# Will this change to a Trainium2 kernel pass its check?

The kernel runs 3 model parts in a row (pe, gru, lumina) on the 8 cores of one Trainium2 chip. It is written with Tile and Bass and kept as a source tree under src/, which a build step joins into one file. The check builds it, runs it in the instruction-level simulator with the race detector on, and compares the outputs with a reference. The source before the change passes.

## The change

~~~diff
--- a/src/common/sections.py
+++ b/src/common/sections.py
@@ -2,10 +2,10 @@
 def trunk(k, name):
     return k.tc.tile_critical(name=name)
 @contextmanager
-def passage(k, name, uses, rows=()):
+def passage(k, name, uses, rows=(), sends=()):
     fin = k.tc.alloc_semaphore(f"fin_{name}")
     lines = (k.pe, k.act, k.dve, k.pool)
-    done = {(fin, len(lines)): k.sb.whole(uses)}
+    done = {(fin, len(lines)): [*k.sb.whole(uses), *(r.buf[:, :, :] for r in sends)]}
     done |= {(r.got, 1): [r.buf[:, :, :]] for r in rows}
     with k.tc.tile_critical(name=name, done=done):
         yield
--- a/src/schedule.py
+++ b/src/schedule.py
@@ -20,7 +20,7 @@
         angles = lumina.Angles(k)
         g, late, early = gru.run(k, entry, [lambda: None, lambda: lumina.prefetch_late(k)])
         x = enter.norm_and_send(k, g, late)
-    with passage(k, "project", plan.PROJECT_USE, (y0, y1)):
+    with passage(k, "project", plan.PROJECT_USE, (y0,), (y1,)):
         ones = enter.blank(k)
         wide, narrow = mlp.rows(k, y)
         k.pe.after(k.dve, narrow)
@@ -32,11 +32,11 @@
         y1.send(k, 64, 32, sb.g_y1[0:32, 1], (k.act, late[1]))
         y1.send(k, 0, 64, sb.g_y1[0:64, 0], (k.act, early()[1]))
         y0.arrived(k, k.sp)
+    y0.store(k, k.outs[0], 10, 0)
+    with passage(k, "heads", plan.HEADS_USE, (y1,)):
+        lumina.weigh_heads(k, turns, v)
         y1.arrived(k, k.sp)
-    y0.store(k, k.outs[0], 10, 0)
     y1.store(k, k.outs[1], 6, 0)
-    with passage(k, "heads", plan.HEADS_USE):
-        lumina.weigh_heads(k, turns, v)
     with passage(k, "middle", plan.MIDDLE_USE):
         x2 = lumina.middle(k, x)
         warm(k, banks.of("warm_wo2"), 12)
~~~

## Review

Nothing has been printed yet apart from the change, which moves the wait y1.arrived from the project passage to the heads passage. What does src/schedule.py hold around the project, heads and middle passages, and in which order do they stand?

~~~text
$ cat -n src/schedule.py | sed -n '1,75p'
1	from concourse import mybir
2	from src.common import banks, tables
3	from src.common.results import Rows
4	from src.common.sections import passage, trunk
5	from src.common.warm import warm
6	from src.gru import layer as gru
7	from src.lumina import enter, plan
8	from src.lumina import layer as lumina
9	from src.lumina import mlp as mlp_of_lumina
10	from src.pe import layer as pe
11	from src.pe import mlp
12	def run(k):
13	    with k.tc.manual_schedule(engines={mybir.EngineType.SP}):
14	        stages(k)
15	def stages(k):
16	    sb = k.sb
17	    y0, y1, y2 = Rows(k, "y0", 160, 1024), Rows(k, "y1", 96, 768), Rows(k, "y2", 32, 1536)
18	    with trunk(k, "trunk"):
19	        y, entry = pe.run(k)
20	        angles = lumina.Angles(k)
21	        g, late, early = gru.run(k, entry, [lambda: None, lambda: lumina.prefetch_late(k)])
22	        x = enter.norm_and_send(k, g, late)
23	    with passage(k, "project", plan.PROJECT_USE, (y0, y1)):
24	        ones = enter.blank(k)
25	        wide, narrow = mlp.rows(k, y)
26	        k.pe.after(k.dve, narrow)
27	        angles.make(k)
28	        k.x.arrived(k.pool, enter.NALL[1])
29	        y0.send(k, 0, 128, sb.pe_y0n[:, 0], (k.act, wide))
30	        y0.send(k, 128, 32, sb.pe_y0n[0:32, 1], (k.dve, narrow))
31	        turns, v = lumina.project_heads(k, angles.mark, ones)
32	        y1.send(k, 64, 32, sb.g_y1[0:32, 1], (k.act, late[1]))
33	        y1.send(k, 0, 64, sb.g_y1[0:64, 0], (k.act, early()[1]))
34	        y0.arrived(k, k.sp)
35	        y1.arrived(k, k.sp)
36	    y0.store(k, k.outs[0], 10, 0)
37	    y1.store(k, k.outs[1], 6, 0)
38	    with passage(k, "heads", plan.HEADS_USE):
39	        lumina.weigh_heads(k, turns, v)
40	    with passage(k, "middle", plan.MIDDLE_USE):
41	        x2 = lumina.middle(k, x)
42	        warm(k, banks.of("warm_wo2"), 12)
43	        tables.use(k, tables.SILU)
44	    with passage(k, "tail", plan.TAIL_USE, (y2,)):
45	        mlp_of_lumina.run(k, x2, lambda cols, ready: y2.send(k, 0, 32, sb.l_yn[:, cols], ready, cols=cols))
46	        k.x.departed(k.pool, k.x.sent)
47	        y2.arrived(k, k.sp)
48	    y2.store(k, k.outs[2], 2, 0)
~~~

The lines show that project sends y0 and y1 and waits for both on k.sp before the change, and that heads follows after the two stores. How does Rows in src/common/results.py allocate buf and got, send, wait and store?

~~~text
$ cat -n src/common/results.py | sed -n '1,70p'
1	from src.common.names import BF, CORES
2	RUN = 2048
3	class Rows:
4	    def __init__(self, k, name, rows, width):
5	        self.name, self.pieces = name, []
6	        self.buf = k.nc.dram_tensor(f"rows_{name}", [CORES, rows, width], BF)
7	        self.got = k.tc.alloc_semaphore(f"got_{name}")
8	    def send(self, k, at, n, src, *ready, cols=slice(None)):
9	        key = f"{self.name}_{at}_{cols.start or 0}"
10	        for line, mark in ready:
11	            k.pool.after(line, mark)
12	        k.x.send(key, self.buf[:, at : at + n, cols], src, repeat="R p f -> S R p f")
13	        self.pieces.append(key)
14	    def arrived(self, k, line):
15	        for key in self.pieces:
16	            k.x.arrived(line, key)
17	        line.e.clobber_nop([line.e.lower_ap(self.buf[:, :, :])])
18	        line.e.nop().then_inc(self.got, 1)
19	    def store(self, k, out, blocks, first):
20	        n = CORES * 16
21	        dst = out[first * n : (first + blocks) * n, :].rearrange("(i c b) d -> i c (b d)", c=CORES, b=16)
22	        src = self.buf[:, 16 * first : 16 * (first + blocks), :].rearrange("c (i b) d -> i c (b d)", b=16)
23	        for i in range(blocks):
24	            k.nc.sync.dma_start(out=dst[i], in_=src[i], cond=k.pid < 1, max_dma_last_dim=RUN)
~~~

The schedule lines did not show how a passage maps its completion counts to tiles, which is the function whose signature the change extends with sends. What does src/common/sections.py do on entry and at the end of a passage?

~~~text
$ cat -n src/common/sections.py | sed -n '1,40p'
1	from contextlib import contextmanager
2	def trunk(k, name):
3	    return k.tc.tile_critical(name=name)
4	@contextmanager
5	def passage(k, name, uses, rows=()):
6	    fin = k.tc.alloc_semaphore(f"fin_{name}")
7	    lines = (k.pe, k.act, k.dve, k.pool)
8	    done = {(fin, len(lines)): k.sb.whole(uses)}
9	    done |= {(r.got, 1): [r.buf[:, :, :]] for r in rows}
10	    with k.tc.tile_critical(name=name, done=done):
11	        yield
12	        for line in lines:
13	            line.after(line, line.n)
14	            line.e.nop().then_inc(fin, 1)
~~~

Rows keeps pieces, sends through k.x, and arrived waits k.x.arrived for each piece, clobbers the whole buf on the line and increments got; sections.py ties fin at count 4 to the whole uses and got at 1 to buf. Where is the class behind k.x, and who calls arrived, departed, send or fin?

~~~text
$ grep -rnE '\.x\.|k\.x|class |arrived|departed|passage\(|tile_critical|alloc_semaphore|clear' src
src/main.py:11:class Kern:
src/pe/norm.py:5:class Norm:
src/pe/output.py:27:        k.x.arrived(k.pe, f"mix{j}")
src/pe/layer.py:10:class Loads:
src/pe/layer.py:42:    k.x.arrived(k.sp, "mix2")
src/pe/layer.py:60:        k.x.departed(line, k.x.sent)
src/pe/project.py:29:class Chunks:
src/pe/attention.py:9:class State:
src/pe/attention.py:65:        k.x.scatter(f"mix{j}", sb.pe_mixall[:, :, own : own + each], sb.pe_mix[:, :, own : own + each])
src/gru/layer.py:16:class Entry:
src/gru/steps.py:8:class Steps:
src/schedule.py:23:    with passage(k, "project", plan.PROJECT_USE, (y0, y1)):
src/schedule.py:28:        k.x.arrived(k.pool, enter.NALL[1])
src/schedule.py:34:        y0.arrived(k, k.sp)
src/schedule.py:35:        y1.arrived(k, k.sp)
src/schedule.py:38:    with passage(k, "heads", plan.HEADS_USE):
src/schedule.py:40:    with passage(k, "middle", plan.MIDDLE_USE):
src/schedule.py:44:    with passage(k, "tail", plan.TAIL_USE, (y2,)):
src/schedule.py:46:        k.x.departed(k.pool, k.x.sent)
src/schedule.py:47:        y2.arrived(k, k.sp)
src/common/arena.py:16:class Arena:
src/common/sections.py:3:    return k.tc.tile_critical(name=name)
src/common/sections.py:5:def passage(k, name, uses, rows=()):
src/common/sections.py:6:    fin = k.tc.alloc_semaphore(f"fin_{name}")
src/common/sections.py:10:    with k.tc.tile_critical(name=name, done=done):
src/common/lines.py:1:class Line:
src/common/lines.py:4:        self.sem = tc.alloc_semaphore(f"line_{name}")
src/common/lines.py:19:class Batch:
src/common/lines.py:21:        self.name, self.sem, self.n = name, tc.alloc_semaphore(f"batch_{name}"), 0
src/common/stream.py:2:class Stream:
src/common/stream.py:5:        self.sems = [tc.alloc_semaphore(f"stream_{i}") for i in range(LANES)]
src/common/results.py:3:class Rows:
src/common/results.py:7:        self.got = k.tc.alloc_semaphore(f"got_{name}")
src/common/results.py:12:        k.x.send(key, self.buf[:, at : at + n, cols], src, repeat="R p f -> S R p f")
src/common/results.py:14:    def arrived(self, k, line):
src/common/results.py:16:            k.x.arrived(line, key)
src/common/rope.py:2:class Tables:
src/common/rope.py:25:class Turn:
src/common/exchange.py:1:class Exchange:
src/common/exchange.py:4:        self.left, self.sent = tc.alloc_semaphore("exchange_left"), 0
(58 lines in all)
~~~

The class is Exchange in src/common/exchange.py, and departed is called in src/pe/layer.py line 60 and src/schedule.py line 46, while the 58-line list was cut at 40. How does Exchange count departures and arrivals, and on which semaphores?

~~~text
$ cat -n src/common/exchange.py | sed -n '1,60p'
1	class Exchange:
2	    def __init__(self, tc, nc):
3	        self.tc, self.nc = tc, nc
4	        self.left, self.sent = tc.alloc_semaphore("exchange_left"), 0
5	        self.came = {}
6	    def send(self, key, dst, src, behind=None, **pattern):
7	        if behind:
8	            self.arrived(*behind)
9	        sem = self.tc.alloc_semaphore(f"came_{key}")
10	        self.nc.gpsimd.remote_dma_broadcast_einops(dst, src, sem, self.left, **pattern)
11	        self.sent += self.nc.gpsimd.remote_dma_broadcast_local_sem_inc
12	        self.came[key] = (sem, 16)
13	        return self.sent
14	    def gather(self, key, dst, src, behind=None):
15	        return self.send(key, dst, src, behind, repeat="R p f -> S p R f")
16	    def scatter(self, key, dst, src, behind=None):
17	        return self.send(key, dst, src, behind, rearrange="R p S f -> S p R f")
18	    def arrived(self, line, key):
19	        sem, value = self.came[key]
20	        if line.seen.get(key, 0) < value:
21	            line.e.wait_ge(sem, value)
22	            line.seen[key] = value
23	    def departed(self, line, sent):
24	        if line.seen.get("left", 0) < sent:
25	            line.e.wait_ge(self.left, sent)
26	            line.seen["left"] = sent
~~~

Exchange gives each key its own came semaphore waited to 16, while departures share exchange_left. Open hazards are later users of the bytes of g_y1 while the y1 sends are in flight, the order of rows_y1 across two passages, fin counts, and SP blocking. Which pages under docs speak of tile_critical, of done and of asynchronous sends that outlive a section?

~~~text
$ grep -rnE 'tile_critical|done=|clobber_nop|outlive' docs
(library or docs, not printed)
~~~

The search pointed to docs/trainium-docs/programming-models/02-tile.md lines 118 to 180 for the rules of sections with done. What do those lines demand of listed tensors, entry waits, left-out tensors and sends that remain in flight?

~~~text
$ cat -n docs/trainium-docs/programming-models/02-tile.md | sed -n '112,186p'
(library or docs, not printed)
~~~

The 02-tile.md lines ask the kernel to list in done= only values at which the tiles are really finished, and, where a transfer's semaphore is left out of done=, to have the section's own code wait for that transfer. These rules leave the bytes of the sent source to the kernel, since fin at 4 counts only the engines PE, ACT, DVE and Pool. Open: bytes of g_y1 in SBUF after project. Where are g_y1 and the arena around it placed and used?

~~~text
$ grep -rnE 'g_y1|PROJECT_USE|HEADS_USE|MIDDLE_USE|TAIL_USE|def whole|g_\w+"' src
src/pe/output.py:47:        sb.k_eps[:, 0:1], BANKS_NORM, sb.pe_h2[:, :, :], lambda i: vectors.col(k, "pe_g_m", i), lambda i: vectors.col(k, "pe_b_m", i), idle,
src/gru/layer.py:29:    late = output.rows(k, g, 4, 2, banks.of("rows1_late")[0], [(k.dve, g.mul_n[5])], sb.g_y1[:, 1])
src/gru/layer.py:30:    return g, late, lambda: output.rows(k, g, 0, 4, banks.of("rows1_early")[0], [(k.act, k.act.n)], sb.g_y1[:, 0])
src/gru/plan.py:6:    ("g_w_in", W0, (P, 6, 2304), BF, "down", "gru"),
src/gru/plan.py:7:    ("g_w_back", W0 + 27648, (P, 6, 2304), BF, "down", "gru"),
src/gru/plan.py:8:    ("g_w_o", W0 + 55296, (P, 6, 768), BF, "down", "l_wo"),
src/gru/plan.py:9:    ("g_h", G0, (P, 2, 192), F32, "down", "gru"),
src/gru/plan.py:10:    ("g_hb", G0 + 1536, (P, 192), BF, "down", "gru"),
src/gru/plan.py:11:    ("g_hT", G0 + 1920, (P, 6, 7, 32), BF, "down", "gru_out"),
src/gru/plan.py:12:    ("g_xT", G0 + 4608, (P, 6, 6, 32), BF, "down", "gru_out"),
src/gru/plan.py:13:    ("g_b_in", G0 + 6912, (1, 2304), BF, "down", "gru"),
src/gru/plan.py:14:    ("g_b_o", G0 + 11520, (1, 768), BF, "down", "l_wo"),
src/gru/plan.py:15:    ("g_r", A0 + 25856, (P, 192), F32, "gru", "gru"),
src/gru/plan.py:16:    ("g_z", A0 + 26624, (P, 192), F32, "gru", "gru"),
src/gru/plan.py:17:    ("g_xn", A0 + 34688, (P, 2, 192), F32, "gru", "gru"),
src/gru/plan.py:18:    ("g_u", A0 + 28160, (P, 192), F32, "gru", "gru"),
src/gru/plan.py:19:    ("g_t", A0 + 28928, (P, 192), F32, "gru", "gru"),
src/gru/plan.py:20:    ("g_n", A0 + 29696, (P, 192), F32, "gru", "gru"),
src/gru/plan.py:21:    ("g_hC", A0 + 33536, (P, 6, 6, 16), BF, "gru", "l_wo"),
src/gru/plan.py:22:    ("g_y1", A0 + 30464, (P, 2, 768), BF, "gru", "l_wo"),
src/gru/load.py:8:    return by_unit("g_w_back", k.sb.g_w_back, k.ins["gru_w_back"])
src/gru/load.py:10:    return by_unit("g_w_o", k.sb.g_w_o, k.ins["gru_w_o"])
src/schedule.py:23:    with passage(k, "project", plan.PROJECT_USE, (y0, y1)):
src/schedule.py:32:        y1.send(k, 64, 32, sb.g_y1[0:32, 1], (k.act, late[1]))
src/schedule.py:33:        y1.send(k, 0, 64, sb.g_y1[0:64, 0], (k.act, early()[1]))
src/schedule.py:38:    with passage(k, "heads", plan.HEADS_USE):
src/schedule.py:40:    with passage(k, "middle", plan.MIDDLE_USE):
src/schedule.py:44:    with passage(k, "tail", plan.TAIL_USE, (y2,)):
src/common/arena.py:28:    def whole(self, names):
src/common/tables.py:1:ATTENTION = "natural_log_exp_and_others"
src/common/vectors.py:3:    ("pe_b_o", 8), ("pe_ls_a", 8), ("pe_g_m", 8), ("pe_b_m", 8), ("pe_b_down", 8), ("pe_ls_m", 8), ("pe_b_up", 32),
src/common/vectors.py:6:HEADS = (("lumina_gq", "lumina_g_qn", "lumina_g_qn"), ("lumina_gk", "lumina_g_kn", "lumina_g_kn"), ("lumina_gqk", "lumina_g_qn", "lumina_g_kn"))
src/common/vectors.py:37:    batch.load(engine, sb.v_ga[:, :], ins["pe_g_a"][:].rearrange("(p c) -> p c", c=8))
src/lumina/plan.py:61:PROJECT_USE = (
src/lumina/plan.py:62:    "k_mats", "k_eps", "v_cols", "pe_y0", "pe_y0n", "g_w_o", "g_hC", "g_b_o", "g_y1", "l_angn", "l_angx", "l_cosT", "l_sinT", "l_mod", "l_g1",
src/lumina/plan.py:65:HEADS_USE = ("k_mats", "k_minus", "l_qa", "l_ka", "l_va", "l_m2", "l_PT", "l_lnr", "l_rl", "l_mix", "l_w_o", "l_send", "l_recv")
src/lumina/plan.py:66:MIDDLE_USE = ("k_mats", "k_eps", "l_mod", "l_g2", "l_recv", "l_x2", "l_xT", "l_x2b", "l_c", "l_sq2", "l_rstd", "l_h2", "l_h2all")
src/lumina/plan.py:67:TAIL_USE = (
src/lumina/enter.py:19:    y = sb.g_y1[0:32, 1]
~~~

g_y1 lies at A0 + 30464 with 2 x 768 values of two bytes, so it ends at A0 + 33536, kept to stage l_wo. Which lumina tiles in src/lumina/plan.py take these bytes after l_wo, and what do the uses list?

~~~text
$ cat -n src/lumina/plan.py | sed -n '1,75p'
1	from src.common.names import BF, F32, P
2	from src.pe.plan import A0
3	W0 = 68608
4	V0 = 4096
5	L0, L1 = A0, A0 + 29184 + 18048
6	ROWS = (
7	    ("l_w_qkv", W0, (P, 12, 576), BF, "down", "l_qkv"),
8	    ("l_w_o", W0 + 13824, (P, 2, 1536), BF, "down", "l_wo"),
9	    ("l_w_mod0", A0 + 29184, (P, 12, 640), BF, "wo", "wo"),
10	    ("l_w_mod3", A0 + 44544, (P, 12, 128), BF, "wo", "wo"),
11	    ("l_w_mod1", 4096, (P, 12, 256), BF, "att", "wo"),
12	    ("l_w_mod2", A0 + 20736, (P, 12, 128), BF, "wo", "wo"),
13	    ("l_w_gate", W0 + 47616, (P, 12, 512), BF, "gru", "l_ff"),
14	    ("l_w_up", W0 + 59904, (P, 12, 512), BF, "gru", "l_ff"),
15	    ("l_w_down", W0 + 72192, (P, 4, 1536), BF, "gru", "l_down"),
16	    ("l_silu", 3264, (P, 12), BF, "start", "wo"),
17	    ("l_modown", 3296, (P, 9), F32, "start", "gru"),
18	    ("l_mod", 3360, (P, 8, 9), F32, "start", "end"),
19	    ("l_g1", 3648, (P, 12), F32, "start", "end"),
20	    ("l_g2", 3712, (P, 12), F32, "start", "end"),
21	    ("l_th", 3776, (P, 12), F32, "start", "gru"),
22	    ("l_c0", 3872, (P, 12), F32, "start", "gru"),
23	    ("l_n", L0, (P, 768), BF, "l_in", "l_in"),
24	    ("l_nT", L0 + 1536, (P, 6, 32), BF, "l_in", "l_in"),
25	    ("l_nall", L0 + 7680, (P, 8, 6, 32), BF, "up", "l_in"),
26	    ("l_xT", L1, (P, 6, 32), BF, "l_in", "l_wo"),
27	    ("l_angx", W0 + 84480, (P, 8, 2, 32, 2), BF, "gru", "l_in"),
28	    ("l_angn", W0 + 86528, (P, 2, 2, 32), BF, "gru", "l_in"),
29	    ("l_cosT", W0 + 86784, (P, 256), BF, "gru", "l_qkv"),
30	    ("l_sinT", W0 + 87296, (P, 256), BF, "gru", "l_qkv"),
31	    ("l_recv", V0, (P, 8, 384), BF, "l_in", "l_down"),
32	    ("l_h2all", V0 + 6144, (P, 8, 12, 32), BF, "l_in", "l_ff"),
33	    ("l_hT", V0 + 12288, (P, 12, 256), BF, "l_in", "l_qkv"),
34	    ("l_sq", V0 + 18432, (P, 3, 256), BF, "l_qkv", "l_qkv"),
35	    ("l_rs", V0 + 19968, (P, 3, 256), F32, "l_qkv", "l_qkv"),
36	    ("l_ln", V0 + 23040, (P, 3, 256), F32, "l_qkv", "l_qkv"),
37	    ("l_qg", V0 + 26112, (P, 3, 256), BF, "l_qkv", "l_qkv"),
38	    ("l_t1", V0 + 27648, (P, 3, 256), BF, "l_qkv", "l_qkv"),
39	    ("l_t2", V0 + 29184, (P, 3, 256), BF, "l_qkv", "l_qkv"),
40	    ("l_qa", V0 + 30720, (P, 3, 256), BF, "l_in", "l_att"),
41	    ("l_ka", V0 + 32256, (P, 3, 256), BF, "l_in", "l_att"),
42	    ("l_va", V0 + 33792, (P, 2, 3, 128), BF, "l_in", "l_att"),
43	    ("l_PT", V0 + 35328, (P, 3, 2, 256), BF, "l_att", "l_att"),
44	    ("l_lnr", V0 + 38400, (P, 2, 256), F32, "l_att", "l_att"),
45	    ("l_rl", V0 + 40448, (P, 2, 256), F32, "l_att", "l_att"),
46	    ("l_m2", V0 + 42496, (P, 6), BF, "l_att", "l_att"),
47	    ("l_mix", V0 + 42528, (P, 2, 256), BF, "l_att", "l_wo"),
48	    ("l_send", V0 + 43552, (P, 8, 12, 32), BF, "l_wo", "l_down"),
49	    ("l_x2", V0 + 18432, (P, 12, 32), F32, "l_wo", "l_down"),
50	    ("l_x2b", V0 + 19968, (P, 12, 32), BF, "l_wo", "l_wo"),
51	    ("l_c", V0 + 20736, (P, 12, 32), F32, "l_wo", "l_wo"),
52	    ("l_sq2", V0 + 22272, (P, 12, 32), BF, "l_wo", "l_wo"),
53	    ("l_rstd", V0 + 23040, (P, 2, 32), F32, "l_wo", "l_wo"),
54	    ("l_h2", V0 + 23296, (P, 12, 32), BF, "l_wo", "l_wo"),
55	    ("l_hid", V0 + 24064, (P, 4, 256), BF, "l_ff", "l_down"),
56	    ("l_sg", V0 + 26112, (P, 2, 256), F32, "l_ff", "l_ff"),
57	    ("l_c2", V0 + 28160, (P, 12, 32), F32, "l_down", "l_down"),
58	    ("l_y", V0 + 29696, (P, 12, 32), BF, "l_down", "end"),
59	    ("l_yn", V0 + 30464, (32, 1536), BF, "l_down", "end"),
60	)
61	PROJECT_USE = (
62	    "k_mats", "k_eps", "v_cols", "pe_y0", "pe_y0n", "g_w_o", "g_hC", "g_b_o", "g_y1", "l_angn", "l_angx", "l_cosT", "l_sinT", "l_mod", "l_g1",
63	    "l_g2", "l_nall", "l_hT", "l_w_qkv", "l_sq", "l_ln", "l_rs", "l_qg", "l_t1", "l_t2", "l_qa", "l_ka", "l_va",
64	)
65	HEADS_USE = ("k_mats", "k_minus", "l_qa", "l_ka", "l_va", "l_m2", "l_PT", "l_lnr", "l_rl", "l_mix", "l_w_o", "l_send", "l_recv")
66	MIDDLE_USE = ("k_mats", "k_eps", "l_mod", "l_g2", "l_recv", "l_x2", "l_xT", "l_x2b", "l_c", "l_sq2", "l_rstd", "l_h2", "l_h2all")
67	TAIL_USE = (
68	    "k_mats", "l_mod", "l_recv", "l_x2", "l_h2all", "l_w_gate", "l_w_up", "l_w_down", "l_sg", "l_hid", "l_send", "l_c2", "l_y", "l_yn",
69	)
~~~

The last lumina tiles in V0 end at 4096 + 43552 + 6144 = 53792. What is A0 in src/pe/plan.py, which fixes the place of g_y1?

~~~text
$ grep -rnE 'A0|^G0|^[A-Z]0,? ?' src
src/pe/plan.py:2:W_QKV, W_O, W_UP, W_DN, A0 = 4096, 10240, 26624, 92160, 157696
src/pe/plan.py:12:    ("pe_hT", A0, (P, 8, 1280), BF, "start", "qkv"),
src/pe/plan.py:14:    ("pe_qb", A0 + 24576, (P, 2, 512), BF, "start", "qkv"),
src/pe/plan.py:15:    ("pe_t1", A0 + 26624, (P, 2, 512), BF, "start", "qkv"),
src/pe/plan.py:17:    ("pe_cvb", A0 + 28672, (P, P), F32, "start", "qkv"),
src/pe/plan.py:18:    ("pe_qa", A0 + 29184, (P, 2, 1280), BF, "start", "att"),
src/pe/plan.py:19:    ("pe_ka", A0 + 34304, (P, 2, 1280), BF, "start", "att"),
src/pe/plan.py:20:    ("pe_va", A0 + 39424, (P, 10, 256), BF, "start", "att"),
src/pe/plan.py:21:    ("pe_cosT", A0 + 44544, (P, 1280), BF, "start", "qkv"),
src/pe/plan.py:22:    ("pe_sinT", A0 + 47104, (P, 1280), BF, "start", "qkv"),
src/pe/plan.py:23:    ("pe_mixall", A0 + 49664, (P, 8, 160), BF, "start", "wo"),
src/pe/plan.py:24:    ("v_bqkv", A0 + 53504, (1, 3, P), BF, "start", "qkv"),
src/pe/plan.py:25:    ("pe_angn", A0 + 52224, (P, 2, 10, 32), BF, "start", "qkv"),
src/pe/plan.py:27:    ("pe_PT0", A0, (P, 10, 512), BF, "att", "att"),
src/pe/plan.py:28:    ("pe_PT1", A0 + 10240, (P, 10, 512), BF, "att", "att"),
src/pe/plan.py:29:    ("pe_m2", A0 + 20480, (P, 2, 4, 2), F32, "att", "att"),
src/pe/plan.py:30:    ("pe_m1", A0 + 20608, (P, 2, 4), BF, "att", "att"),
src/pe/plan.py:31:    ("pe_ln", A0 + 20672, (P, 512), F32, "att", "att"),
src/pe/plan.py:32:    ("pe_rl", A0 + 22720, (P, 512), F32, "att", "att"),
src/pe/plan.py:33:    ("pe_mix", A0 + 24768, (P, 8, 160), BF, "att", "wo"),
src/pe/plan.py:34:    ("pe_xo", A0 + 44544, (P, 2, 1024), BF, "att", "att"),
src/pe/plan.py:35:    ("pe_xT", A0 + 52224, (P, 8, 160), BF, "att", "wo"),
src/pe/plan.py:36:    ("pe_x2", A0, (P, 8, 160), F32, "wo", "down"),
src/pe/plan.py:37:    ("pe_x2b", A0 + 5120, (P, 8, 160), BF, "wo", "wo"),
src/pe/plan.py:38:    ("pe_c", A0 + 7680, (P, 8, 160), F32, "wo", "wo"),
src/pe/plan.py:39:    ("pe_sq", A0 + 12800, (P, 8, 160), BF, "wo", "wo"),
src/pe/plan.py:40:    ("pe_h2", A0 + 15360, (P, 8, 160), BF, "wo", "up"),
src/pe/plan.py:41:    ("pe_rstd", A0 + 17920, (P, 2, 160), F32, "wo", "wo"),
src/pe/plan.py:42:    ("pe_hid", A0 + 29184, (P, 32, 160), BF, "up", "down"),
src/pe/plan.py:43:    ("pe_y0", A0 + 19200, (P, 8, 160), BF, "down", "l_in"),
src/pe/plan.py:44:    ("pe_y0n", A0 + 21760, (P, 2, 1024), BF, "down", "l_qkv"),
src/gru/plan.py:2:from src.pe.plan import A0
src/gru/plan.py:3:W0 = 4096
src/gru/plan.py:4:G0 = A0 + 29184 + 10240
src/gru/plan.py:15:    ("g_r", A0 + 25856, (P, 192), F32, "gru", "gru"),
src/gru/plan.py:16:    ("g_z", A0 + 26624, (P, 192), F32, "gru", "gru"),
src/gru/plan.py:17:    ("g_xn", A0 + 34688, (P, 2, 192), F32, "gru", "gru"),
src/gru/plan.py:18:    ("g_u", A0 + 28160, (P, 192), F32, "gru", "gru"),
src/gru/plan.py:19:    ("g_t", A0 + 28928, (P, 192), F32, "gru", "gru"),
src/gru/plan.py:20:    ("g_n", A0 + 29696, (P, 192), F32, "gru", "gru"),
(49 lines in all)
~~~

A0 is 157696, so g_y1 occupies offsets 188160 to 191232, away from lumina rows in V0 and W0. Ahead of the moved wait on SP stand y0.store and any SP work inside weigh_heads; middle comes after it. What do prefetch_late, weigh_heads and middle in src/lumina/layer.py call?

~~~text
$ cat -n src/lumina/layer.py | sed -n '1,30p'
1	from src.lumina import attention, enter, load, mod, output, project
2	def prefetch_early(k):
3	    for key, out, in_ in load.projection_weights(k):
4	        k.stream.push(key, out, in_, [(k.pe, k.up_done[7])])
5	def prefetch_late(k):
6	    k.sp.after(k.pe, k.pe.n)
7	    for key, out, in_ in load.mlp_weights(k):
8	        k.stream.push(key, out, in_, [(k.pe, k.down_done)])
9	class Angles:
10	    def __init__(self, k):
11	        self.batch, self.mark = enter.load_angles(k), None
12	    def make(self, k):
13	        self.mark = enter.tables(k, self.batch)
14	def project_heads(k, angles, ones):
15	    return project.run(k, enter.spread(k, mod.gains(k)), angles, ones)
16	def weigh_heads(k, turns, v):
17	    output.partials(k, attention.run(k, turns, v))
18	def middle(k, x):
19	    return output.finish(k, x)
~~~

weigh_heads names no SP work in layer.py. Whether a push, a sync DMA or an SP wait stands inside the heads section was not shown by layer.py, where weigh_heads holds only the calls of attention.run and output.partials. Which lines of src use k.stream.push, nc.sync, k.sp or rows_ buffers?

~~~text
$ grep -rnE 'stream\.push|nc\.sync|k\.sp\b|send_free|\.buf\b|\.got\b|prefetch|self\.sp|Stream\(' src
src/main.py:17:        self.pool, self.sp = Line(tc, nc.gpsimd, "pool"), Line(tc, nc.sync, "sp")
src/main.py:18:        self.stream, self.x = Stream(tc, self.sp), Exchange(tc, nc)
src/main.py:19:        self.up_done, self.send_free = {}, 0
src/pe/layer.py:28:    loads.x[TILES - 1].done(k.sp)
src/pe/layer.py:30:        k.stream.push(key, out, in_)
src/pe/layer.py:36:    k.sp.after(k.dve, projected.turns[2, 0].done)
src/pe/layer.py:39:        k.stream.push(key, out, in_)
src/pe/layer.py:42:    k.x.arrived(k.sp, "mix2")
src/pe/layer.py:44:        k.stream.push(key, out, in_, [free])
src/pe/layer.py:46:    k.stream.push(*mod_loads[3], [(k.dve, x_mark)])
src/pe/layer.py:61:    gru_layer.prefetch(k)
src/pe/layer.py:62:    lumina_layer.prefetch_early(k)
src/pe/load.py:6:        batches[t].load(k.nc.sync, k.sb.pe_x[:, t], k.ins["pe_x"][t * 128 : (t + 1) * 128, :])
src/pe/load.py:9:        batch.load(k.nc.sync, k.sb.pe_angn[:, i], k.ins[name][:, :].rearrange("(t p) d -> p t d", p=128))
src/pe/load.py:14:    batch.load(nc.sync, sb.pe_xo[:, 0], mine[0:1, 0:8].squeeze(0))
src/pe/load.py:15:    batch.load(nc.sync, sb.pe_xo[0:32, 1], mine[0:1, 8:10].squeeze(0))
src/gru/layer.py:5:def prefetch(k):
src/gru/layer.py:9:            k.stream.push(key, out, in_, [(k.pe, mark)])
src/gru/layer.py:18:        self.k, self.g, self.small, self.spread = k, steps.Steps(), small, None
src/gru/layer.py:23:            self.spread = state.spread_input(self.k, c, mark)
src/schedule.py:21:        g, late, early = gru.run(k, entry, [lambda: None, lambda: lumina.prefetch_late(k)])
src/schedule.py:34:        y0.arrived(k, k.sp)
src/schedule.py:35:        y1.arrived(k, k.sp)
src/schedule.py:47:        y2.arrived(k, k.sp)
src/common/sections.py:9:    done |= {(r.got, 1): [r.buf[:, :, :]] for r in rows}
src/common/stream.py:4:        self.sp = sp
src/common/stream.py:11:            self.sp.e.wait_ge(self.sems[lane], 16 * (i // LANES))
src/common/stream.py:13:            self.sp.after(line, mark)
src/common/stream.py:14:        self.sp.e.dma_start(out=out, in_=in_).then_inc(self.sems[lane], 16)
src/common/results.py:6:        self.buf = k.nc.dram_tensor(f"rows_{name}", [CORES, rows, width], BF)
src/common/results.py:7:        self.got = k.tc.alloc_semaphore(f"got_{name}")
src/common/results.py:12:        k.x.send(key, self.buf[:, at : at + n, cols], src, repeat="R p f -> S R p f")
src/common/results.py:17:        line.e.clobber_nop([line.e.lower_ap(self.buf[:, :, :])])
src/common/results.py:18:        line.e.nop().then_inc(self.got, 1)
src/common/results.py:22:        src = self.buf[:, 16 * first : 16 * (first + blocks), :].rearrange("c (i b) d -> i c (b d)", b=16)
src/common/results.py:24:            k.nc.sync.dma_start(out=dst[i], in_=src[i], cond=k.pid < 1, max_dma_last_dim=RUN)
src/common/vectors.py:42:    ins, engine = k.ins, k.nc.sync
src/lumina/reduce.py:9:    k.x.departed(line, k.send_free)
src/lumina/layer.py:2:def prefetch_early(k):
src/lumina/layer.py:4:        k.stream.push(key, out, in_, [(k.pe, k.up_done[7])])
(44 lines in all)
~~~

The push search showed SP pushes in the layer.py files of pe, gru and lumina, in code called from the trunk in schedule.py; its list was cut at 40 of 44 lines. No read line left a hazard that fires. Does the check on the changed kernel report a pass or an error?

## Verdict

1. The change moves the SP wait for y1 into heads, moves y1.store behind heads, and lists rows_y1 under fin_project at 4 and got_y1 at 1 in heads.
2. Overwrite or early read of rows_y1: fin does not show arrival, but results.py 16 to 18 waits for both came semaphores on SP, clobbers the buffer and raises got_y1, and y1.store stands behind it and depends on it.
3. Counts: sections.py 12 to 14 gives fin one increment from each of PE, ACT, DVE and Pool, so 4 needs all four; got_y1 gets its single increment inside heads; each came semaphore belongs to one key (exchange.py 9).
4. Source g_y1: at 157696 + 30464 = 188160, ending at 191232; the rows of src/lumina/plan.py in V0 and W0 end below it.
5. Blocking: y1.send stays in project; the pushes printed lie in code the trunk calls, and layer.py shows no SP work in heads, so SP waiting in heads holds back no feed of it. The clobber waits for fin_project, which needs no later SP work.
6. Departures on exchange_left keep their waits.
7. The weightiest risk, the untrue fin value, is likely harmless: the next access is the guarded clobber. Not read: the race detector itself.

Forecast: passes.

## The check

~~~text
tile_stack_pe_gru_lumina.py: 46 modules, 1837 lines
Relative error of output 0 in the simulator: 2.944e-03
Relative error of output 1 in the simulator: 3.911e-03
Relative error of output 2 in the simulator: 4.373e-03
1 passed
~~~

## What the pass rests on

The check passed with relative errors of 2.944e-03, 3.911e-03 and 4.373e-03, so the run showed a pass and no error. Of the y1 sends, the fin count shows only that they were issued. Does the kernel fail once the two came waits of y1 on SP are gone and the clobber, got_y1 and the store stay?

The SP waits on the came semaphores of the two y1 pieces, in Rows.arrived of src/common/results.py lines 15 and 16, now stand in heads. Of the y1 sends, fin_project at 4 shows only that Pool issued them, so these waits are what shows that the rows of the cores have landed in rows_y1. Without them the clobber still waits for fin_project, SP raises got_y1, and y1.store reads rows_y1 while the transfers can still be writing it. The kernel should fail with an unordered access between a y1 transfer and that clobber or store.

~~~diff
--- a/src/common/results.py
+++ b/src/common/results.py
@@ -12,7 +12,7 @@
         k.x.send(key, self.buf[:, at : at + n, cols], src, repeat="R p f -> S R p f")
         self.pieces.append(key)
     def arrived(self, k, line):
-        for key in self.pieces:
+        for key in (self.pieces if self.name != "y1" else ()):
             k.x.arrived(line, key)
         line.e.clobber_nop([line.e.lower_ap(self.buf[:, :, :])])
         line.e.nop().then_inc(self.got, 1)
~~~

The build is accepted and the run likely ends in a data race, RaceCondition, on rows_y1 between a remote write of a y1 piece and the SP clobber or the y1.store read.

~~~text
tile_stack_pe_gru_lumina.py: 46 modules, 1837 lines
E   concourse.bass_interp.WorkerRaceCondition: Worker process crashed during simulation: 1 (exit code 1)
E   Worker 1 raised bass_rust.RaceCondition: Multi-core race on rows_y1: prior op issued by core 0, current op issued by core 0 (detected on core 0)
E   READ(rows_y1) without proper synchronization with prior op WRITE(rows_y1) that updates came_y1_0_0 to 2, but this READ only waited on came_y1_0_0 >= 0. The current op is SDMA packets on HWDGE queue of SP (qSPDynamicHW) engines 0,1,2,3,4,5,6,7 (#89 on engine 0).
E   Prior Instruction I-3670 :  PL RemoteDMABroadcastHostgenTriggerAnt wait:S[line_act]>=190 out=[dt.bfloat16@rows_y1_set:[[1, 1], [1, 565248]]] in=[dt.bfloat16@timed_kernel/g_y1_171_set:[[1536, 64], [1, 768]]] contiguous_bytes=1536 remote_sem=144 remote_sem_name=came_y1_0_0 local_sem_update=SyncUpdate(sync_type='semaphore', id=112, ant_name='exchange_left', update_mode='sem-add-imm', update_value=16, update_reg=None) src_stride_d=0 src_stride_i=262144 src_stride_j=0 dst_stride_s=147456 dst_stride_i=1536 dst_stride_j=0 dim_i=64 dim_j=1 dst_shared=False cce=0 cce_dtype=0 replica_group_size=8 port_peer_only=False  layer=timed_kernel
E   Current Instruction I-3856 :  SP DMACopy wait:S[DMAHW2_88]>=16 out=[dt.bfloat16@out_1_set:R[SP_tmp_4505][[12288, 8], [1024, 12], [1, 1024]], R64[SP_bcreg1_lo:SP_bcreg1_hi]] in=[dt.bfloat16@rows_y1_set:[[73728, 8], [1024, 12], [1, 1024]], R64[SP_bcreg1_lo:SP_bcreg1_hi]] queue=qSPDynamicHW mode=Copy oob_is_err=False cce_op=AluOpType.bypass single_packet=False ant_dge_precooked=False  update:S[DMAHW2_88]+=16 layer=timed_kernel
E   Prior WRITE AP: PhysicalAccessPattern(ap=[[768, 64], [1, 768]], offset=0, dtype=dt.bfloat16, dynamic_ap_info=None, memref='rows_y1', memsetref='rows_y1_set', shape_register=None, bass_ap=None)
E   Current READ AP: PhysicalAccessPattern(ap=[[73728, 8], [1024, 12], [1, 1024]], offset=0, dtype=dt.bfloat16, dynamic_ap_info=None, memref='rows_y1', memsetref='rows_y1_set', shape_register=None, bass_ap=None)
E   Shadow view of prior WRITE:2159
E   Shadow view of current READ:2296
E   Prior Instruction Traceback:
E     File "test_sim_stack_pe_gru_lumina.py", line 1161, in test_tile_stack_pe_gru_lumina
E       _rtest()
E     File "test_sim_stack_pe_gru_lumina.py", line 867, in test_tile_stack_pe_gru_lumina
E       _ret = tile_stack_pe_gru_lumina_kernel(tc, ins, outs)
E     File "src/main.py:35, in tile_stack_pe_gru_lumina_kernel
E       schedule__run(k)
E     File "src/schedule.py:14, in schedule__run
E       schedule__stages(k)
E     File "src/schedule.py:33, in schedule__stages
E       y1.send(k, 0, 64, sb.g_y1[0:64, 0], (k.act, early()[1]))
E     File "src/common/results.py:12, in send
E       k.x.send(key, self.buf[:, at : at + n, cols], src, repeat="R p f -> S R p f")
E     File "src/common/exchange.py:10, in send
E       self.nc.gpsimd.remote_dma_broadcast_einops(dst, src, sem, self.left, **pattern)
E     File "concourse/bass.py", line 830, in remote_dma_broadcast_einops
E   Current Instruction Traceback:
E     File "test_sim_stack_pe_gru_lumina.py", line 1161, in test_tile_stack_pe_gru_lumina
E       _rtest()
E     File "test_sim_stack_pe_gru_lumina.py", line 867, in test_tile_stack_pe_gru_lumina
E       _ret = tile_stack_pe_gru_lumina_kernel(tc, ins, outs)
E     File "src/main.py:35, in tile_stack_pe_gru_lumina_kernel
E       schedule__run(k)
E     File "src/schedule.py:14, in schedule__run
E       schedule__stages(k)
E     File "src/schedule.py:39, in schedule__stages
E       y1.store(k, k.outs[1], 6, 0)
E     File "src/common/results.py:24, in store
E       k.nc.sync.dma_start(out=dst[i], in_=src[i], cond=k.pid < 1, max_dma_last_dim=common_results__RUN)
E   caused by RuntimeError: in instruction I-3856: OpDebugInfo(OpDebugInfoData { op_name: None, tensorizer_id: None, filename: Some("tile_stack_pe_gru_lumina.py"), lineno: Some(153), bass_funcname: Some("common_results__Rows.store"), kernel_name: Some("test_tile_stack_pe_gru_lumina:timed_kernel"), 
1 failed
~~~

## Why

In the changed kernel, Rows.arrived in src/common/results.py still has SP wait on both came semaphores of y1, now inside heads, before the clobber of rows_y1 and the increment of got_y1; y1.store follows in src/schedule.py. That version passed. With the two y1 waits removed and the clobber, got_y1 and the store kept, the run failed with RaceCondition: the store's read of rows_y1 had waited only for came_y1_0_0 >= 0 against core 0's own y1 broadcast. The runs do not isolate the new entry of rows_y1 under fin_project, nor each of the two waits. In these versions, the store of rows_y1 held where SP had first waited for the y1 arrivals, whichever passage contained those waits, and raced where got_y1 was raised without them.

Read before the verdict: src/schedule.py:1-75, src/common/results.py:1-70, src/common/sections.py:1-40, src/common/exchange.py:1-60, docs/trainium-docs/programming-models/02-tile.md:112-186, src/lumina/plan.py:1-75, src/lumina/layer.py:1-30.
